# Will this change to a Trainium2 kernel pass its check?

The kernel runs 3 model parts in a row (lintf, moonenc, read2) on the 8 cores of one Trainium2 chip. It is written with Tile and Bass and kept as a source tree under src/, which a build step joins into one file. The check builds it, runs it in the instruction-level simulator with the race detector on, and compares the outputs with a reference. The source before the change passes.

## The change

~~~diff
--- a/src/common/arena.py
+++ b/src/common/arena.py
@@ -79,7 +79,7 @@
     **rows(
         180224,
         ("r_hidT_all", [96, 8, 2, 128], BF), *((f"r_dg{k}", [128, 128], BF) for k in range(8)), ("r_out", [128, 576], BF),
-        ("r_sq", [128, 576], F32), ("r_m", [128, 6], F32), ("r_nm", [128, 6], F32), ("r_al", [128, 6], F32), ("r_s", [128, 6], F32),
+        ("r_m", [128, 6], F32), ("r_nm", [128, 6], F32), ("r_al", [128, 6], F32), ("r_s", [128, 6], F32),
         ("r_l", [128, 6], F32), ("r_ml", [128, 2], F32), ("r_mls", [128, 8, 2], F32), ("r_w", [128, 8], F32), ("r_wl", [128, 8], F32), ("r_fin", [128, 4], F32),
         ("r_y", [128, 576], F32),
     ),
--- a/src/lintf/mlp.py
+++ b/src/lintf/mlp.py
@@ -1,5 +1,5 @@
 from concourse import mybir
-from src.common import exchange, pipe, stream
+from src.common import exchange, pipe, stream, warm
 from src.lintf import config as C
 ACTF = mybir.ActivationFunctionType
 def up(e):
@@ -43,6 +43,8 @@
             n = stream.feed(e, done, loads, n)
             up(e)
             down(e)
+            warm.claim(e, done, 4)
+            warm.fill(e, 4, 8, last=True)
         for k in (0, 1):
             exchange.scatter(cc, sb(f"yr{k}")[:], sb(f"yT{k}")[:], "R p S c t -> S p R c t", slot=k)
     return n
--- a/src/moonenc/handover.py
+++ b/src/moonenc/handover.py
@@ -22,6 +22,6 @@
             evac.table(e, mybir.ActivationFunctionType.Exp).then_inc(s("f_spare"), 1)
             table.claim(e, done, *units, banks=[4, 5])
             table.flips(e, *units, banks=[4, 5])
-            warm.fill(e, 6, 6, last=True)
+            warm.fill(e, 6, 12, last=True)
         layer.gather_features(cc, e)
 
--- a/src/moonenc/layer.py
+++ b/src/moonenc/layer.py
@@ -89,7 +89,7 @@
             if units[1]:
                 table.claim(e, done, *units, banks=[6, 7])
                 table.flips(e, *units, banks=[6, 7])
-            warm.fill(e, 2, 34 if last else 12, last=True)
+            warm.fill(e, 2, 34 if last else 20, last=True)
         if last:
             exchange.gather(cc, got[:], out[:], "R p f -> S p R f")
         else:
--- a/src/read2/down.py
+++ b/src/read2/down.py
@@ -17,15 +17,15 @@
     e.pe.wait_ge(e.sem("d_n"), 4)
     blocks = [(ps[:, c, :], h[:, 128 * c : 128 * c + 128]) for c in range(4)] + [(ps[0:64, 4, :], h[:, 512:576])]
     pipe.transposes(e.pe, blocks, e.sb("ident")[:]).then_inc(e.sem("d_t"), 1)
-    e.act.wait_ge(e.sem("d_t"), 1)
-    e.act.copy(e.sb("r_hT")[:, 0:4, :], ps[:, 0:4, :])
-    e.act.copy(e.sb("r_hT")[0:64, 4, :], ps[0:64, 4, :]).then_inc(e.sem("d_t"), 1)
+    e.dve.wait_ge(e.sem("d_t"), 1)
+    e.dve.tensor_copy(e.sb("r_hT")[:, 0:4, :], ps[:, 0:4, :])
+    e.dve.tensor_copy(e.sb("r_hT")[0:64, 4, :], ps[0:64, 4, :]).then_inc(e.sem("d_t"), 1)
 def run(e):
     s, sb = e.sem, e.sb
     done = {
         (s("d_ps"), 2): [sb("r_hidT_all")[:], sb("r_wd0")[:], sb("r_wd1")[:]],
         (s("d_y"), 2): [e.pairs[0][:], sb("r_x")[:]],
-        (s("d_n"), 4): [sb("r_y")[:], sb("r_sq")[:], sb("r_ss")[:], sb("r_go")[:], sb("power")[:]],
+        (s("d_n"), 4): [sb("r_y")[:], e.pairs[3][:], sb("r_ss")[:], sb("r_go")[:], sb("power")[:]],
         (s("d_t"), 2): [sb("r_h2")[:], sb("r_hT")[:], sb("ident")[:], e.pairs[1][:]],
     }
     with e.tc.tile_critical(name="read_down", done=done):
--- a/src/read2/gate.py
+++ b/src/read2/gate.py
@@ -29,6 +29,7 @@
     e.dve.wait_ge(s, 3)
     e.dve.scalar_tensor_tensor(hid[:], a[:], 0.5, ps[:, 1, :], ALU.mult, ALU.mult).then_inc(s, 1)
     flat = e.bank(2, [96, 2, 128], BF)
+    warm.fill(e, 4, 6)
     e.pe.wait_ge(s, 4)
     pipe.transposes(e.pe, [(flat[:, m, :], hid[:, 96 * m : 96 * m + 96]) for m in (0, 1)], e.sb("ident")[:]).then_inc(s, 1)
     e.act.wait_ge(s, 5)
@@ -37,13 +38,14 @@
     s, sb = e.sem, e.sb
     done = {
         (s("g_in"), 2): [sb("y1_all")[:]],
-        (s("g_n"), 4): [sb("r_x")[:], sb("r_sq")[:], sb("r_ss")[:], sb("r_gm")[:], sb("power")[:]],
+        (s("g_n"), 4): [sb("r_x")[:], e.pairs[3][:], sb("r_ss")[:], sb("r_gm")[:], sb("power")[:]],
         (s("g_t"), 2): [sb("r_h")[:], e.pairs[0][:]],
         (s("g_h"), 6): [sb("r_hT6")[:], sb("r_gu")[:], sb("r_a")[:], sb("r_hid")[:], sb("r_hidT")[:], e.pairs[0][:], e.pairs[1][:]],
         (s("g_zero"), 1): [sb("r_hT")[:]],
     }
     with e.tc.tile_critical(name="read_gate", done=done):
         warm.claim(e, done, 4)
+        warm.fill(e, 4, 15)
         e.pool.memset(sb("r_hT")[64:128, 4, :], 0.0).then_inc(s("g_zero"), 1)
         e.pool.wait_ge(s("g_zero"), 1)
         intake(e)
@@ -51,6 +53,7 @@
             eng.wait_ge(s("g_in"), 2)
         norm.rms(e, sb("r_x")[:], sb("r_h")[:], sb("r_gm")[:], 0, s("g_n"))
         flip(e)
+        warm.fill(e, 4, 4)
         hidden(e)
         warm.fill(e, 4, 14, last=True)
 
--- a/src/read2/norm.py
+++ b/src/read2/norm.py
@@ -3,7 +3,7 @@
 ALU, ACTF = mybir.AluOpType, mybir.ActivationFunctionType
 def rms(e, x, out, gain, k, sem):
     ss, p = e.sb("r_ss")[:, k : k + 1], e.pool
-    e.act.activation(e.sb("r_sq")[:], x, ACTF.Square, accum_out=ss).then_inc(sem, 1)
+    e.act.activation(e.bank(6, [128, 576]), x, ACTF.Square, accum_out=ss).then_inc(sem, 1)
     p.wait_ge(sem, 1)
     p.tensor_scalar(ss, ss, 1.0 / C.WIDTH, C.EPS, ALU.mult, ALU.add).then_inc(sem, 1)
     p.wait_ge(sem, 2)
~~~

## Review

Nothing has been printed so far except the change itself, which adds warm fills, moves the square output from r_sq to PSUM bank 6, and moves two copies in src/read2/down.py from act to dve. This look is to find where warm.claim, warm.fill, warm.py itself and r_sq appear over the whole of src/.

~~~text
$ grep -rnE 'warm|r_sq' src
src/common/warm.py:6:        product.then_inc(e.sem("warm"), 1)
src/common/warm.py:8:    done[(e.sem("warm"), 1)] = [e.sb("ident")[:], e.sb("mask3")[:], *(e.pairs[p][:] for p in sorted({k // 2 for k in banks}))]
src/common/arena.py:82:        ("r_sq", [128, 576], F32), ("r_m", [128, 6], F32), ("r_nm", [128, 6], F32), ("r_al", [128, 6], F32), ("r_s", [128, 6], F32),
src/moonenc/handover.py:2:from src.common import evac, exchange, warm
src/moonenc/handover.py:17:            warm.claim(e, done, 6)
src/moonenc/handover.py:18:            warm.fill(e, 6, 10)
src/moonenc/handover.py:25:            warm.fill(e, 6, 6, last=True)
src/moonenc/layer.py:2:from src.common import evac, exchange, stream, warm
src/moonenc/layer.py:30:            warm.claim(e, done, 2)
src/moonenc/layer.py:45:            warm.fill(e, 2, 3)
src/moonenc/layer.py:51:            warm.fill(e, 2, 8, last=True)
src/moonenc/layer.py:80:            warm.claim(e, done, 2)
src/moonenc/layer.py:81:            warm.fill(e, 2, 4)
src/moonenc/layer.py:85:                warm.fill(e, 2, 10)
src/moonenc/layer.py:92:            warm.fill(e, 2, 34 if last else 12, last=True)
src/read2/down.py:2:from src.common import pipe, warm
src/read2/down.py:28:        (s("d_n"), 4): [sb("r_y")[:], sb("r_sq")[:], sb("r_ss")[:], sb("r_go")[:], sb("power")[:]],
src/read2/down.py:34:        warm.claim(e, done, 4)
src/read2/down.py:35:        warm.fill(e, 4, 14)
src/read2/down.py:38:        warm.fill(e, 4, 4, last=True)
src/read2/norm.py:6:    e.act.activation(e.sb("r_sq")[:], x, ACTF.Square, accum_out=ss).then_inc(sem, 1)
src/read2/readout.py:2:from src.common import pipe, warm
src/read2/readout.py:106:        warm.claim(e, done, 4)
src/read2/readout.py:107:        warm.fill(e, 4, 44, last=True)
src/read2/gate.py:2:from src.common import pipe, warm
src/read2/gate.py:40:        (s("g_n"), 4): [sb("r_x")[:], sb("r_sq")[:], sb("r_ss")[:], sb("r_gm")[:], sb("power")[:]],
src/read2/gate.py:46:        warm.claim(e, done, 4)
src/read2/gate.py:55:        warm.fill(e, 4, 14, last=True)
src/lintf/project.py:2:from src.common import evac, exchange, norms, pipe, stream, warm
src/lintf/project.py:67:            warm.fill(e, 4, 14)
src/lintf/project.py:73:            warm.claim(e, done, 0, 4)
src/lintf/project.py:74:            warm.fill(e, 0, 16, last=True)
src/lintf/front.py:2:from src.common import evac, exchange, stream, warm
src/lintf/front.py:34:        warm.claim(e, done, 7)
src/lintf/front.py:35:        warm.fill(e, 7, 20)
src/lintf/front.py:51:        warm.fill(e, 7, 5)
src/lintf/front.py:72:        warm.fill(e, 7, 10, last=True)
~~~

The grep listed r_sq in arena.py, down.py, gate.py and norm.py, and showed warm.py incrementing one semaphore named warm. This look is to find how claim and fill choose their bank and which products increment the warm semaphore.

~~~text
$ cat -n src/common/warm.py | sed -n '1,30p'
1	def fill(e, bank, n, last=False):
2	    mask = e.sb("mask3")[:].rearrange("p b t -> p (b t)")
3	    for _ in range(n):
4	        product = e.pe.matmul(e.bank(bank, [128, 384]), e.sb("ident")[:], mask, start=True, stop=True)
5	    if last:
6	        product.then_inc(e.sem("warm"), 1)
7	def claim(e, done, *banks):
8	    done[(e.sem("warm"), 1)] = [e.sb("ident")[:], e.sb("mask3")[:], *(e.pairs[p][:] for p in sorted({k // 2 for k in banks}))]
~~~

Fill multiplies ident by mask3 into the given bank, and with last=True its last product alone increments warm; without it none does. This look is to find what up and down in the lintf multilayer section write, which banks they use, and what done declares.

~~~text
$ cat -n src/lintf/mlp.py | sed -n '1,60p'
1	from concourse import mybir
2	from src.common import exchange, pipe, stream
3	from src.lintf import config as C
4	ACTF = mybir.ActivationFunctionType
5	def up(e):
6	    pe, w = e.pe, e.sb("w_mup")
7	    for u in range(8):
8	        n, m = divmod(u, 4)
9	        ps, hT = e.bank(4 + u % 4, [128, 8, 48]), e.sb(f"h2T_a{n}")
10	        if u > 3:
11	            pe.wait_ge(e.sem("m_gelu"), u - 3)
12	        pipe.accumulate(pe, ps, [(w[:, c, m::4], hT[:, :, c, :]) for c in range(C.KC)]).then_inc(e.sem("m_up"), 1)
13	        e.act.wait_ge(e.sem("m_up"), u + 1)
14	        out = e.sb("hidT")[:, m, C.HALF * n : C.HALF * n + C.HALF].rearrange("p (r t) -> p r t", r=8)
15	        e.act.activation(out, ps, ACTF.Gelu_apprx_tanh, bias=e.sb("vec2")[:, C.BUP + m : C.BUP + m + 1]).then_inc(e.sem("m_gelu"), 1)
16	def down(e):
17	    pe, hid, w = e.pe, e.sb("hidT"), e.sb("w_mdown")
18	    for d in range(16):
19	        c, n = divmod(d, 2)
20	        ps = e.bank(d % 4, [128, 384])
21	        pe.wait_ge(e.sem("m_gelu"), 4 * n + 4)
22	        if c > 1:
23	            pe.wait_ge(e.sem(f"m_y{n}"), c - 1)
24	        half = slice(C.HALF * n, C.HALF * n + C.HALF)
25	        pipe.accumulate(pe, ps, [(w[:, m, 128 * c : 128 * c + 128], hid[:, m, half]) for m in range(C.MC)]).then_inc(e.sem("m_dn"), 1)
26	        out, src = e.sb(f"yT{c // 4}")[:, :, c % 4, 48 * n : 48 * n + 48], ps.rearrange("p (s t) -> p s t", s=8)
27	        eng = e.act if n else e.dve
28	        eng.wait_ge(e.sem("m_dn"), d + 1)
29	        (eng.copy(out, src) if n else eng.tensor_copy(out, src)).then_inc(e.sem(f"m_y{n}"), 1)
30	def run(e, loads, n):
31	    s, sb = e.sem, e.sb
32	    done = {
33	        (s("m_up"), 4): [sb("h2T_a0")[:]],
34	        (s("m_up"), 8): [sb("h2T_a1")[:], sb("w_mup")[:]],
35	        (s("m_gelu"), 8): [sb("vec2")[:], e.pairs[2][:], e.pairs[3][:]],
36	        (s("m_y0"), 4): [sb("yT0")[:]], (s("m_y1"), 4): [sb("yT0")[:]],
37	        (s("m_dn"), 16): [sb("hidT")[:], sb("w_mdown")[:]],
38	        (s("m_y0"), 8): [sb("yT1")[:], e.pairs[0][:], e.pairs[1][:]], (s("m_y1"), 8): [sb("yT1")[:], e.pairs[0][:], e.pairs[1][:]],
39	    }
40	    with exchange.meet(e, [sb("yr0"), sb("yr1")], sems=2) as cc:
41	        with e.tc.tile_critical(name="lintf_mlp", done=done):
42	            e.sp.wait_ge(s("m_up"), 1)
43	            n = stream.feed(e, done, loads, n)
44	            up(e)
45	            down(e)
46	        for k in (0, 1):
47	            exchange.scatter(cc, sb(f"yr{k}")[:], sb(f"yT{k}")[:], "R p S c t -> S p R c t", slot=k)
48	    return n
~~~

In mlp.py the added fill follows down, whose PE waits reach m_gelu 8 when n is 1 (line 21). Open hazards: the rewritten row of r_sq, bank 6 against its users, the warm count. Where does arena.py place the row from 180224?

~~~text
$ cat -n src/common/arena.py | sed -n '1,80p'
1	from concourse import mybir
2	BF, F32 = mybir.dt.bfloat16, mybir.dt.float32
3	SIZE = 212480
4	def rows(at, *specs):
5	    out = {}
6	    for name, shape, dtype in specs:
7	        n = 2 if dtype is BF else 4
8	        for d in shape[1:]:
9	            n *= d
10	        out[name] = (at, shape, dtype)
11	        at += n + 31 & ~31
12	    out["end"] = (at, None, None)
13	    return out
14	LINTF_FRONT = rows(
15	    55296,
16	    *((f"x{g}", [128, 2, 1024], BF) for g in range(3)),
17	    *((f"hn{i}", [128, 1024], BF) for i in range(6)),
18	    ("hT", [128, 8, 768], BF),
19	    ("wq", [128, 8, 128], BF), ("wk", [128, 8, 128], BF), ("wv", [128, 8, 128], BF),
20	    ("qz", [128, 2, 768], BF), ("kT", [128, 768], BF), ("vaug", [128, 6, 2, 65], BF),
21	    ("elu0", [128, 2, 256], F32), ("elu1", [128, 2, 256], F32),
22	    ("mixn", [128, 6, 128], BF), ("mixT", [128, 768], BF),
23	    ("in_st", [128, 6, 2, 6], F32), ("in_mv", [128, 6, 2], F32), ("den", [128, 4], F32),
24	)
25	LINTF_SCORES = rows(LINTF_FRONT["hn0"][0], *((f"sT{g}{h}", [128, 1408], BF) for g in range(2) for h in range(2)))
26	LINTF_MID = rows(
27	    116736,
28	    ("w_o", [128, 8, 1024], BF),
29	    ("w_mup", [128, 8, 512], BF), ("w_mdown", [128, 4, 1024], BF),
30	    ("h2T_a0", [128, 8, 8, 48], BF), ("h2T_a1", [128, 8, 8, 48], BF), ("hidT", [128, 4, 768], BF),
31	    ("yT0", [128, 8, 4, 96], BF), ("yT1", [128, 8, 4, 96], BF),
32	    ("yr0", [128, 8, 4, 96], BF), ("yr1", [128, 8, 4, 96], BF),
33	    ("mix_r", [128, 8, 96], BF),
34	    ("x_own", [96, 1024], BF), ("row", [96, 1024], BF), ("xb", [96, 1024], F32), ("res", [96, 1024], F32),
35	    ("h2n", [96, 1024], BF), ("h2T", [128, 2, 8, 48], BF),
36	)
37	LINTF_OUT = rows(LINTF_MID["h2n"][0], ("y0", [96, 1024], BF))
38	MOON_W = {
39	    **rows(116736, ("mw_up", [128, 4, 1664], BF), ("m_bdown", [96, 2, 416], BF), ("mw_qkv", [104, 4, 3, 52], BF)),
40	    **rows(133120, ("mw_o", [52, 8, 416], BF)),
41	    **rows(149504, ("mw_down", [128, 13, 416], BF)),
42	}
43	MOON = rows(
44	    161792,
45	    ("m_n", [96, 416], BF), ("m_hT", [104, 4, 96], BF), ("m_hT_all", [104, 4, 768], BF),
46	    ("m_qk", [128, 6, 2, 52], BF), ("m_rot", [128, 8, 3, 2, 16], F32),
47	    ("m_qkT", [128, 2, 768], BF), ("m_vaug", [128, 6, 53], BF), ("m_negm", [128, 6], BF), ("m_inv", [128, 6], F32), ("m_max", [128, 6, 2], F32),
48	    ("r_gm", [128, 576], BF), ("r_go", [128, 576], BF),
49	)
50	MOON_LATE = rows(
51	    180224,
52	    *((f"m_pT{k}", [128, 768], BF) for k in range(3)),
53	    ("m_mixn", [128, 6, 52], BF), ("m_mixT", [52, 768], BF), ("m_mix_r", [52, 8, 96], BF),
54	    ("m_hid", [128, 13, 96], BF), ("m_h2T", [128, 4, 96], BF),
55	)
56	MOON_X = rows(192512, ("m_x", [96, 416], F32), ("m_xb", [96, 416], F32))
57	MOON_OUT = rows(161792 + 832 + 768, ("y1_all", [96, 8, 416], BF), ("m_y", [96, 416], BF))
58	TABLE = {
59	    **rows(0, *((f"tab{k}", [128, 4, 576], BF) for k in range(12))),
60	    **rows(55296, *((f"tabT{k}", [128, 5, 512], BF) for k in range(12))),
61	}
62	READ_W = {
63	    **rows(139776, ("r_wd1", [96, 8, 576], BF)),
64	    **rows(196096, ("r_wd0", [96, 8, 576], BF)),
65	    **rows(133120, ("r_gu", [96, 6, 2, 192], BF)),
66	}
67	READ = {
68	    **rows(
69	        170880,
70	        ("r_x", [128, 576], BF), ("r_h", [128, 576], BF), ("r_hT6", [96, 6, 128], BF), ("r_a", [128, 192], F32),
71	        ("r_hid", [128, 192], BF), ("r_hidT", [96, 2, 128], BF), ("r_ss", [128, 2], F32),
72	    ),
73	    **rows(
74	        116736,
75	        *((f"r_p{k}", [128, 1024], BF) for k in range(2)), *((f"r_pT{k}", [128, 8, 128], BF) for k in range(2)),
76	        ("r_acc", [128, 576], F32), ("r_h2", [128, 576], BF), ("r_hT", [128, 5, 128], BF),
77	    ),
78	    **rows(149504, ("r_o", [128, 8, 576], BF), ("r_send", [128, 576], BF)),
79	    **rows(
80	        180224,
~~~

Line 82 puts r_sq between r_out and r_m, so removing it moves r_m to r_y down by 2304 bytes (576 times 4), onto rows of MOON_LATE also starting at 180224. This look is to find which lines define bank, pairs and sb, and how a tile gets its place.

~~~text
$ grep -rnE 'def |class |PLAN|pairs|release|alloc' src/common
src/common/warm.py:1:def fill(e, bank, n, last=False):
src/common/warm.py:7:def claim(e, done, *banks):
src/common/warm.py:8:    done[(e.sem("warm"), 1)] = [e.sb("ident")[:], e.sb("mask3")[:], *(e.pairs[p][:] for p in sorted({k // 2 for k in banks}))]
src/common/arena.py:4:def rows(at, *specs):
src/common/arena.py:97:PLAN = {}
src/common/arena.py:99:    PLAN.update({k: v for k, v in part.items() if k != "end"})
src/common/arena.py:101:def psum(nc):
src/common/arena.py:102:    return [nc.alloc_psum_tensor(f"pair{k}", [128, 2, 512], F32) for k in range(4)]
src/common/pipe.py:1:def accumulate(pe, out, pairs, begun=None):
src/common/pipe.py:2:    pairs = list(pairs)
src/common/pipe.py:3:    for k, (lhsT, rhs) in enumerate(pairs):
src/common/pipe.py:4:        last = pe.matmul(out, lhsT, rhs, start=k == 0, stop=k == len(pairs) - 1)
src/common/pipe.py:8:def transposes(pe, blocks, ident):
src/common/stream.py:2:def feed(e, done, loads, first, queue=None):
src/common/stream.py:9:def section(e, loads, first, label, queue=None):
src/common/evac.py:3:def affine_v(v, out, src, gain, bias):
src/common/evac.py:5:def affine_a(a, out, src, gain, bias):
src/common/evac.py:7:def table(e, func):
src/common/consts.py:3:def build(e):
src/common/consts.py:13:def moon(e):
src/common/consts.py:20:def table(e):
src/common/env.py:2:class Env:
src/common/env.py:3:    def __init__(self, tc, ins, outs):
src/common/env.py:8:        self.pairs = arena.psum(nc)
src/common/env.py:9:    def sb(self, name):
src/common/env.py:11:            offset, shape, dtype = arena.PLAN[name]
src/common/env.py:12:            self.placed[name] = self.nc.alloc_sbuf_tensor_at(name, shape, dtype, offset=self.base + offset)
src/common/env.py:14:    def sem(self, name):
src/common/env.py:17:            self.sems[name] = self.tc.alloc_semaphore(name)
src/common/env.py:19:    def bank(self, k, shape, dtype=arena.F32):
src/common/env.py:20:        pair = self.pairs[k // 2][:] if dtype is arena.F32 else self.pairs[k // 2][:].bitcast(dtype)
src/common/exchange.py:2:def meet(e, outs, sems=1, stream=None):
src/common/exchange.py:4:def gather(cc, out, src, pattern, slot=0):
src/common/exchange.py:7:def scatter(cc, out, src, pattern, slot=0, block=False):
src/common/norms.py:3:def moments(v, x, st, mv, sem, n):
src/common/norms.py:11:def rstd(pool, mv, eps, power, sem, n):
src/common/norms.py:16:def normalize(eng, out, x, mv):
~~~

The grep showed that sb places tiles by fixed offset at env.py line 12. This look is to find how bank cuts a [128, 576] view out of a pair, and how semaphores are numbered.

~~~text
$ cat -n src/common/env.py | sed -n '1,40p'
1	from src.common import arena, sems
2	class Env:
3	    def __init__(self, tc, ins, outs):
4	        self.tc, self.nc, self.ins, self.outs = tc, tc.nc, ins, outs
5	        nc = tc.nc
6	        self.pe, self.act, self.dve, self.pool, self.sp = nc.tensor, nc.scalar, nc.vector, nc.gpsimd, nc.sync
7	        self.base, self.placed, self.sems = nc.sbuf_base + 31 & ~31, {}, {}
8	        self.pairs = arena.psum(nc)
9	    def sb(self, name):
10	        if name not in self.placed:
11	            offset, shape, dtype = arena.PLAN[name]
12	            self.placed[name] = self.nc.alloc_sbuf_tensor_at(name, shape, dtype, offset=self.base + offset)
13	        return self.placed[name]
14	    def sem(self, name):
15	        name = sems.OF.get(name, name)
16	        if name not in self.sems:
17	            self.sems[name] = self.tc.alloc_semaphore(name)
18	        return self.sems[name]
19	    def bank(self, k, shape, dtype=arena.F32):
20	        pair = self.pairs[k // 2][:] if dtype is arena.F32 else self.pairs[k // 2][:].bitcast(dtype)
21	        n = 1
22	        for d in shape[1:]:
23	            n *= d
24	        flat = pair.rearrange("p b f -> p (b f)")
25	        start = (k % 2) * (flat.shape[1] // 2)
26	        ap = flat[: shape[0], start : start + n]
27	        if len(shape) == 2:
28	            return ap
29	        names = "abcd"[: len(shape) - 1]
30	        return ap.rearrange(f"p ({' '.join(names)}) -> p {' '.join(names)}", **dict(zip(names, shape[1:])))
~~~

Bank cuts columns from the flat pair, so bank 6 with 576 F32 columns spans 2304 bytes, past the 512 columns of one bank, into bank 7; semaphore names pass through sems.OF. This look is to find which names share one semaphore with warm, g_n, d_n, d_t and m_dn.

~~~text
$ cat -n src/common/sems.py | sed -n '1,60p'
1	SHARED = {
2	    "pe0": "in_tp o_ps m_up f_ps a_qkv b_o d_ps s_l e_ps",
3	    "pe1": "in_qk_ps o_tp m_dn a_qk_tp b_up s_t",
4	    "pe2": "in_v_ps a_s b_dn s_o",
5	    "pe3": "in_s_ps a_sT",
6	    "pe4": "in_mix a_mix",
7	    "pe5": "in_mix_tp a_mix_tp u_ps",
8	    "dve0": "in_ln o_hn f_y a_rot b_y d_y s_m e_dg",
9	    "dve1": "in_hT_v o_hT0 m_y0 a_qkT1 s_acc e_out1",
10	    "dve5": "in_v a_mixT1",
11	    "dve2": "in_qk a_max",
12	    "dve3": "in_mixn a_mixn",
13	    "dve4": "in_hn s_sum",
14	    "act0": "in_hT_a o_hT1 m_gelu a_qkT0 b_hid s_p e_out0",
15	    "act1": "in_elu m_y1 a_p s_al",
16	    "act2": "in_mixT a_mixT0 s_pT",
17	    "act4": "a_cp u_ev",
18	    "act3": "o_spare f_spare a_spare b_spare",
19	    "pool0": "in_vec o_xb",
20	    "pool1": "in_xb o_vec b_xb",
21	    "pool2": "in_rstd",
22	    "chain0": "o_ln f_ln b_ln g_n d_n e_c",
23	    "chain1": "g_h d_t",
24	}
25	OF = {name: shared for shared, names in SHARED.items() for name in names.split()}
~~~

Names share semaphores across sections: g_n with d_n in chain0, g_h with d_t in chain1; warm appears in none of the groups of lines 2 to 23. This look is to find what rms does after the square: who waits on it, which order its four increments have, and whether the square output in PSUM has any reader.

~~~text
$ cat -n src/read2/norm.py | sed -n '1,30p'
1	from concourse import mybir
2	from src.read2 import config as C
3	ALU, ACTF = mybir.AluOpType, mybir.ActivationFunctionType
4	def rms(e, x, out, gain, k, sem):
5	    ss, p = e.sb("r_ss")[:, k : k + 1], e.pool
6	    e.act.activation(e.sb("r_sq")[:], x, ACTF.Square, accum_out=ss).then_inc(sem, 1)
7	    p.wait_ge(sem, 1)
8	    p.tensor_scalar(ss, ss, 1.0 / C.WIDTH, C.EPS, ALU.mult, ALU.add).then_inc(sem, 1)
9	    p.wait_ge(sem, 2)
10	    p.tensor_tensor(ss, ss, e.sb("power")[:], ALU.pow).then_inc(sem, 1)
11	    e.dve.wait_ge(sem, 3)
12	    e.dve.scalar_tensor_tensor(out, x, ss, gain, ALU.mult, ALU.mult).then_inc(sem, 1)
~~~

In norm.py the square output has no reader inside rms; Pool waits on its increment and then on its own, and DVE on count 3. By arithmetic from 180224, the row after r_out starts at 187520, so the moved rows overlap m_mix_r and m_hid. This read is to find how layer.block and layer.attention order the fills, the table flips on banks 6 and 7 and the waits before them.

~~~text
$ cat -n src/moonenc/layer.py | sed -n '5,84p'
5	ACTF = mybir.ActivationFunctionType
6	def attention(e, loads, n, units):
7	    s, sb, tiles = e.sem, e.sb, C.TILES
8	    done = {
9	        (s("a_qkv"), 2): [sb("m_hT_all")[:], sb("mw_qkv")[:]],
10	        (s("a_rot"), 4): [sb("m_rot")[:], sb("m_cos")[:], sb("m_sin")[:]],
11	        (s("a_qk_tp"), 2): [sb("m_qk")[:]],
12	        (s("a_qkT0"), 1): [], (s("a_qkT1"), 1): [], (s("a_s"), 2 * tiles): [],
13	        (s("a_max"), 3 * tiles): [e.pairs[0][:], sb("m_max")[:]],
14	        (s("a_sT"), tiles): [sb("m_qkT")[:], sb("m_negm")[:]],
15	        (s("a_p"), tiles): [e.pairs[1][:], e.pairs[2][:]],
16	        (s("a_mix"), tiles): [sb("m_vaug")[:], *(sb(f"m_pT{k}")[:] for k in range(3))],
17	        (s("a_mixn"), 4): [sb("m_inv")[:]],
18	        (s("a_mix_tp"), 2): [sb("m_mixn")[:]],
19	        (s("a_cp"), 2): [],
20	        (s("a_mixT0"), 1): [sb("m_mixT")[:], e.pairs[3][:]], (s("a_mixT1"), 1): [sb("m_mixT")[:], e.pairs[3][:]],
21	        (s("a_spare"), 1): [sb("spare")[:], sb("power")[:]],
22	    }
23	    with exchange.meet(e, [sb("m_mix_r")]) as cc:
24	        with e.tc.tile_critical(name="moon_attend", done=done):
25	            e.sp.wait_ge(s("a_qkv"), 2)
26	            n = stream.feed(e, done, loads, n)
27	            for b in (0, 1):
28	                qkv.project(e, b)
29	                qkv.rotate(e, b)
30	            warm.claim(e, done, 2)
31	            qkv.flip(e, 0)
32	            qkv.flip(e, 1)
33	            attend.rowmax(e, 0)
34	            for j in range(tiles):
35	                if j + 1 < tiles:
36	                    attend.rowmax(e, j + 1)
37	                attend.weights(e, j)
38	                if j == 5:
39	                    attend.divide(e, 0)
40	                if j > 0:
41	                    attend.mix(e, j - 1)
42	            attend.turn(e, 0)
43	            attend.mix(e, 5)
44	            attend.divide(e, 1)
45	            warm.fill(e, 2, 3)
46	            attend.turn(e, 1)
47	            evac.table(e, ACTF.Gelu_apprx_tanh).then_inc(s("a_spare"), 1)
48	            if units[1]:
49	                table.claim(e, done, *units, banks=[0, 1])
50	                table.flips(e, *units, banks=[0, 1])
51	            warm.fill(e, 2, 8, last=True)
52	        exchange.scatter(cc, sb("m_mix_r")[:], sb("m_mixT")[:], "R p (S t) -> S p R t", block=True)
53	    return n
54	def block(e, layer, x, loads, n, mid, units):
55	    s, sb, last = e.sem, e.sb, layer == C.LAYERS - 1
56	    out = sb("m_y") if last else sb("m_x")
57	    got = sb("y1_all") if last else sb("m_hT_all")
58	    chain = 8 if last else 15
59	    done = {
60	        (s("b_o"), 1): [sb("m_mix_r")[:], sb("mw_o")[:]],
61	        (s("b_ln"), chain): [x[:], sb("m_st")[:], sb("m_mv")[:], sb("m_n")[:], sb("m_gm")[:], e.pairs[0][:]],
62	        (s("b_xb"), 1): [sb("m_bdown")[:]],
63	        (s("b_up"), 3): [sb("mw_up")[:], sb("m_h2T")[:]],
64	        (s("b_hid"), 3): [e.pairs[1][:], e.pairs[2][:]],
65	        (s("b_dn"), 1): [sb("m_hid")[:], sb("mw_down")[:]],
66	        (s("b_y"), 1): [sb("m_xb")[:], sb("m_x")[:], out[:], e.pairs[2][:]],
67	    }
68	    done[(s("b_spare"), 1)] = [sb("spare")[:], sb("power")[:]]
69	    if not last:
70	        done[(s("b_ln"), chain)] += [sb("m_x")[:], sb("m_ga")[:], sb("m_hT")[:]]
71	    with exchange.meet(e, [got]) as cc:
72	        with e.tc.tile_critical(name="moon_block", done=done):
73	            e.sp.wait_ge(s("b_o"), 1)
74	            n = stream.feed(e, done, loads, n)
75	            mlp.project(e, x[:, 0:416])
76	            table.claim(e, done, *mid, banks=[6, 7], act_only=True)
77	            table.flips_on_act(e, mid[0], 0, mid[1], banks=[6, 7])
78	            norm.to_features(e, sb("m_x")[:], sb("m_h2T")[:104], sb("m_gm")[:, layer, :], 1, s("b_ln"), 1)
79	            mlp.carry(e, layer)
80	            warm.claim(e, done, 2)
81	            warm.fill(e, 2, 4)
82	            mlp.up(e)
83	            mlp.down(e, out[:])
84	            if not last:
~~~

Layer.py shows m_mix_r ends under b_o in line 60, and lines 76 and 77 flip tables on banks 6 and 7 in each block, before gate reaches bank 6. This look is to find in all of src/ where claim, flips and flips_on_act are defined, and which names carry u_ps and u_ev.

~~~text
$ grep -rnE 'def (claim|flips|flips_on_act)|u_ps"|u_ev"|import .*table' src
src/common/warm.py:7:def claim(e, done, *banks):
src/common/sems.py:7:    "pe5": "in_mix_tp a_mix_tp u_ps",
src/common/sems.py:17:    "act4": "a_cp u_ev",
src/moonenc/handover.py:5:from src.read2 import table
src/moonenc/layer.py:4:from src.read2 import table
src/read2/table.py:14:def claim(e, done, first, count, banks, act_only=False):
src/read2/table.py:19:        done[(s("u_ps"), count)] = [e.sb("ident")[:], *(e.sb(f"tab{k}")[:] for k in pieces)]
src/read2/table.py:20:        done[(s("u_ev"), count)] = kept
src/read2/table.py:25:def flips(e, first, count, banks):
src/read2/table.py:37:def flips_on_act(e, first, start, count, banks):
src/read2/table.py:42:            e.pe.wait_ge(s("u_ev"), k - ring + 1)
src/read2/table.py:43:        pipe.transposes(e.pe, blocks, e.sb("ident")[:]).then_inc(s("u_ps"), 1)
src/read2/table.py:44:        e.act.wait_ge(s("u_ps"), k + 1)
src/read2/table.py:47:        last.then_inc(s("u_ev"), 1)
src/lintf/project.py:5:from src.read2 import table
~~~

The grep showed claim at line 14 and the flips at lines 25 and 37 of src/read2/table.py, with u_ps and u_ev as keys of done at lines 19 and 20. This look is to find which counts and which engines free the claimed pairs, and which engine evacuates bank 6.

~~~text
$ cat -n src/read2/table.py | sed -n '1,50p'
1	from src.common import pipe
2	from src.common.arena import BF
3	UNITS = 30
4	def _unit(e, q, bank):
5	    g, u = divmod(q, 5)
6	    if u < 4:
7	        k, c = 2 * g + u // 2, 2 * (u % 2)
8	        ps = e.bank(bank, [128, 2, 512], BF)
9	        blocks = [(ps[:, n, 128 * b : 128 * b + 128], e.sb(f"tab{k}")[:, b, 128 * (c + n) : 128 * (c + n) + 128]) for n in (0, 1) for b in range(4)]
10	        return blocks, [(e.sb(f"tabT{k}")[:, c : c + 2, :], ps)]
11	    ps = e.bank(bank, [64, 2, 512], BF)
12	    blocks = [(ps[:, n, 128 * b : 128 * b + 128], e.sb(f"tab{2 * g + n}")[:, b, 512:576]) for n in (0, 1) for b in range(4)]
13	    return blocks, [(e.sb(f"tabT{2 * g + n}")[0:64, 4, :], ps[:, n, :]) for n in (0, 1)]
14	def claim(e, done, first, count, banks, act_only=False):
15	    s = e.sem
16	    pieces = sorted({2 * (q // 5) + n for q in range(first, first + count) for n in ((q % 5) // 2,) * (q % 5 < 4) + (0, 1) * (q % 5 == 4)})
17	    kept = [*(e.pairs[p][:] for p in sorted({k // 2 for k in banks})), *(e.sb(f"tabT{k}")[:] for k in pieces)]
18	    if act_only:
19	        done[(s("u_ps"), count)] = [e.sb("ident")[:], *(e.sb(f"tab{k}")[:] for k in pieces)]
20	        done[(s("u_ev"), count)] = kept
21	    else:
22	        done[(s("t_ps"), count)] = [e.sb("ident")[:], *(e.sb(f"tab{k}")[:] for k in pieces)]
23	        for b in (0, 1):
24	            done[(s(f"t_ev{b}"), (count + 1 - b) // 2)] = kept
25	def flips(e, first, count, banks):
26	    s, ring = e.sem, len(banks)
27	    for k in range(count):
28	        blocks, moves = _unit(e, first + k, banks[k % ring])
29	        if k >= ring:
30	            e.pe.wait_ge(s(f"t_ev{k % 2}"), (k - ring) // 2 + 1)
31	        pipe.transposes(e.pe, blocks, e.sb("ident")[:]).then_inc(s("t_ps"), 1)
32	        eng = e.act if k % 2 else e.dve
33	        eng.wait_ge(s("t_ps"), k + 1)
34	        for out, src in moves:
35	            last = eng.copy(out, src) if k % 2 else eng.tensor_copy(out, src)
36	        last.then_inc(s(f"t_ev{k % 2}"), 1)
37	def flips_on_act(e, first, start, count, banks):
38	    s, ring = e.sem, len(banks)
39	    for k in range(start, start + count):
40	        blocks, moves = _unit(e, first + k, banks[k % ring])
41	        if k >= ring:
42	            e.pe.wait_ge(s("u_ev"), k - ring + 1)
43	        pipe.transposes(e.pe, blocks, e.sb("ident")[:]).then_inc(s("u_ps"), 1)
44	        e.act.wait_ge(s("u_ps"), k + 1)
45	        for out, src in moves:
46	            last = e.act.copy(out, src)
47	        last.then_inc(s("u_ev"), 1)
~~~

Table.py frees pair 3 under u_ev and t_ev after the DVE and ACT copies, so those keys cover the evacuations before gate's square. This look is to find what readout uses of pair 3, r_hT and the moved tiles.

~~~text
$ cat -n src/read2/readout.py | sed -n '1,80p'
1	from concourse import mybir
2	from src.common import pipe, warm
3	from src.common.arena import BF
4	from src.read2 import config as C
5	ALU, ACTF, AX = mybir.AluOpType, mybir.ActivationFunctionType, mybir.AxisListType
6	LAST = C.GROUPS - 1
7	def _max(e, g):
8	    return e.sb("r_ml")[:, 0:1] if g == LAST else e.sb("r_m")[:, g : g + 1]
9	def logits(e, g):
10	    if g > 1:
11	        e.pe.wait_ge(e.sem("s_p"), g - 1)
12	    for n in (0, 1):
13	        ps, tabT, hT = e.bank(2 * (g % 2) + n, [128, 512]), e.sb(f"tabT{2 * g + n}"), e.sb("r_hT")
14	        last = pipe.accumulate(e.pe, ps, [(hT[:, c, :], tabT[:, c, :]) for c in range(5)])
15	    last.then_inc(e.sem("s_l"), 1)
16	def weights(e, g):
17	    v, a, s, m, nm = e.dve, e.act, e.sem("s_m"), _max(e, g), e.sb("r_nm")[:, g : g + 1]
18	    ps, own = e.bank(2 * (g % 2), [128, 1024]), e.sb("r_fin")[:, 0:1]
19	    v.wait_ge(e.sem("s_l"), g + 1)
20	    v.tensor_reduce(own if g else m, ps, AX.X, ALU.max).then_inc(s, 1)
21	    v.wait_ge(s, 3 * g + 1)
22	    if g:
23	        v.tensor_tensor(m, own, _max(e, g - 1), ALU.max).then_inc(s, 1)
24	    else:
25	        v.tensor_copy(e.sb("r_fin")[:, 1:2], m).then_inc(s, 1)
26	    v.wait_ge(s, 3 * g + 2)
27	    v.tensor_scalar_mul(nm, m, -1.0).then_inc(s, 1)
28	    a.wait_ge(s, 3 * g + 3)
29	    if g > 1:
30	        a.wait_ge(e.sem("s_t"), g - 1)
31	    a.activation(e.sb(f"r_p{g % 2}")[:], ps, ACTF.Exp, bias=nm, accum_out=e.sb("r_s")[:, g : g + 1]).then_inc(e.sem("s_p"), 1)
32	    if g:
33	        a.activation(e.sb("r_al")[:, g : g + 1], _max(e, g - 1), ACTF.Exp, bias=nm).then_inc(e.sem("s_al"), 1)
34	def total(e, g):
35	    v, l, s = e.dve, e.sb("r_l"), e.sem("s_sum")
36	    out, own = e.sb("r_ml")[:, 1:2] if g == LAST else l[:, g : g + 1], e.sb("r_s")[:, g : g + 1]
37	    v.wait_ge(e.sem("s_p"), g + 1)
38	    if g:
39	        v.wait_ge(e.sem("s_al"), g)
40	        v.wait_ge(s, g)
41	        v.scalar_tensor_tensor(out, l[:, g - 1 : g], e.sb("r_al")[:, g : g + 1], own, ALU.mult, ALU.add).then_inc(s, 1)
42	    else:
43	        v.tensor_copy(out, own).then_inc(s, 1)
44	def turn(e, g):
45	    ps, p = e.bank(4 + g % 2, [128, 8, 128], BF), e.sb(f"r_p{g % 2}")
46	    e.pe.wait_ge(e.sem("s_p"), g + 1)
47	    if g > 1:
48	        e.pe.wait_ge(e.sem("s_pT"), g - 1)
49	    pipe.transposes(e.pe, [(ps[:, b, :], p[:, 128 * b : 128 * b + 128]) for b in range(8)], e.sb("ident")[:]).then_inc(e.sem("s_t"), 1)
50	    e.act.wait_ge(e.sem("s_t"), g + 1)
51	    if g > 1:
52	        e.act.wait_ge(e.sem("s_o"), g - 1)
53	    e.act.copy(e.sb(f"r_pT{g % 2}")[:], ps).then_inc(e.sem("s_pT"), 1)
54	def gather(e, g):
55	    e.pe.wait_ge(e.sem("s_pT"), g + 1)
56	    if g:
57	        e.pe.wait_ge(e.sem("s_acc"), 2 * g)
58	    halves = [e.bank(6 + n, [128, C.HALF]) for n in (0, 1)]
59	    for b in range(8):
60	        for n in (0, 1):
61	            rows = e.sb(f"tab{2 * g + b // 4}")[:, b % 4, C.HALF * n : C.HALF * n + C.HALF]
62	            last = e.pe.matmul(halves[n], e.sb(f"r_pT{g % 2}")[:, b, :], rows, start=b == 0, stop=b == 7)
63	    last.then_inc(e.sem("s_o"), 1)
64	def add(e, g):
65	    v, acc, s = e.dve, e.sb("r_acc"), e.sem("s_acc")
66	    out = e.sb("r_send") if g == LAST else acc
67	    v.wait_ge(e.sem("s_o"), g + 1)
68	    if g:
69	        v.wait_ge(s, 2 * g)
70	    for n in (0, 1):
71	        ps, cols = e.bank(6 + n, [128, C.HALF]), slice(C.HALF * n, C.HALF * n + C.HALF)
72	        if g:
73	            v.scalar_tensor_tensor(out[:, cols], acc[:, cols], e.sb("r_al")[:, g : g + 1], ps, ALU.mult, ALU.add).then_inc(s, 1)
74	        else:
75	            v.tensor_copy(out[:, cols], ps).then_inc(s, 1)
76	def section(e):
77	    s, sb, n = e.sem, e.sb, C.GROUPS
78	    done = {
79	        (s("s_sum"), n): [sb("r_ml")[:], sb("r_l")[:], sb("r_s")[:]],
80	        (s("s_l"), n): [sb("r_hT")[:], *(sb(f"tabT{k}")[:] for k in range(12))],
~~~

Readout's PE reads r_hT and writes pair 3 halves, and those accesses come after Tile's wait on d_t and d_n; PE logic in the section orders itself by s_ semaphores. Still open: an ACT write running from bank 6 into bank 7. Does the changed kernel pass the check?

## Verdict

1. The change moves rms's discarded square from r_sq to pair 3, shifts r_m to r_y down 2304 bytes (576 times 4), lengthens or adds fills, and moves the r_hT copies to DVE.
2. Pair 3: layer.py lines 76 and 90 claim it under u_ev and t_ev (table.py lines 20 and 24). Now g_n 4 and d_n 4 list it, and Pool's wait on count 1 orders the square before count 4. Readout's PE therefore waits for d_n; gate and down fill bank 4, in pair 2.
3. Moved rows: from 187520 they share bytes with m_mix_r, m_hid and yr1. b_o and b_dn release the first two.
4. lintf mlp fill: PE has waited for m_gelu 8 (mlp.py line 21), so the ACT reads of bank 4 are over; the claim adds pair 2 under warm 1, incremented once. warm shares no name in sems.py.
5. Copies: DVE waits d_t 1 from PE and raises d_t to 2; the done list uses 2 as before.
6. The greatest risk is the ACT write of 2304 bytes across banks 6 and 7. It fits the pair of 1024 columns. A refusal is not excluded; likely accepted.

Forecast: passes.

## The check

~~~text
tile_stack_lintf_moonenc_read2.py: 38 modules, 1356 lines
Relative error of output 0 in the simulator: 3.109e-03
Relative error of output 1 in the simulator: 3.564e-03
Relative error of output 2 in the simulator: 8.972e-03
1 passed
~~~

## What the pass rests on

The run passed, with errors of 3.109e-03, 3.564e-03 and 8.972e-03, so the ACT write across banks 6 and 7 was accepted; the output does not show what the handshake waits for. The added fill in src/lintf/mlp.py shares bank 4 with up, and only its place after down orders it there. Does moving the claim and fill ahead of down make the check report a conflict on pair 2?

The added fill writes bank 4 on PE, the bank from which ACT reads the product of unit 4 in up (mlp.py lines 9 and 15). In up, PE waits at most for m_gelu 4, at unit 7, which covers units 0 to 3. The wait for m_gelu 8 comes in down, at line 21 for n equal to 1. With the fill ahead of down, nothing in the body orders it after the ACT read of unit 4, so the race detector should report PE against ACT on bank 4.

~~~diff
--- a/src/lintf/mlp.py
+++ b/src/lintf/mlp.py
@@ -42,9 +42,9 @@
             e.sp.wait_ge(s("m_up"), 1)
             n = stream.feed(e, done, loads, n)
             up(e)
-            down(e)
             warm.claim(e, done, 4)
             warm.fill(e, 4, 8, last=True)
+            down(e)
         for k in (0, 1):
             exchange.scatter(cc, sb(f"yr{k}")[:], sb(f"yT{k}")[:], "R p S c t -> S p R c t", slot=k)
     return n
~~~

A data race: the race detector stops the run in lintf_mlp, likely as RaceCondition or a PSUM bank conflict, between a PE matmul of fill into bank 4 and the ACT Gelu read of unit 4.

~~~text
tile_stack_lintf_moonenc_read2.py: 38 modules, 1356 lines
E   concourse.bass_interp.WorkerRaceCondition: Worker process crashed during simulation: 1 (exit code 1), 2 (exit code 1), 3 (exit code 1), 4 (exit code 1), 5 (exit code 1), 6 (exit code 1), 7 (exit code 1), 8 (exit code 1)
E   Worker 1 raised bass_rust.PsumBankConflict: PSUM bank conflict (core 0): PE WRITE(pair2) and the earlier Activation READ(pair2) both use PSUM bank 4, partitions 0-31, and nothing orders them: the earlier instruction is Activation instruction #49 and engine PE is only synchronized with Activation instructions through #48. Two engines may not access one 2048-byte PSUM bank within the same 32-partition quadrant at the same time, reads included and whether or not their bytes overlap (here partitions 0-127 on Activation and 0-127 on PE): the bank is one single-ported RAM per partition and the hardware does not arbitrate. On trn2 the NEFF runs to completion and NRT reports TRAINIUM_NC_ERROR_TYPE_PSUM_COLLISION (NRT_EXEC_COMPLETED_WITH_ERR, code 1004), a colliding read can return corrupted data and a colliding Activation or DVE write is mostly dropped; measured for every pairing of a PE write, an Activation read or write and a DVE read or write in one block, clean across quadrants and across banks. Order the two with a semaphore wait, or put them on different banks. (neuron-cc's schedul
E   Prior Instruction I-1015 : ACT Activation wait:S[pe0]>=10 out=[dt.bfloat16@timed_kernel/hidT_939_set+384:[[3072, 128], [1, 384]]] in=[dt.float32@pair2_set:[[1024, 128], [1, 384]], dt.float32@timed_kernel/vec2_755_set+16:[[20, 128], [1, 1]], 1, 0] func=ActivationFunctionType.Gelu_apprx_tanh  update:S[act0]++1 layer=timed_kernel
E   Current Instruction I-1049 :  PE Matmult out=[dt.float32@pair2_set:[[1024, 128], [1, 384]]] in=[dt.bfloat16@timed_kernel/mask3_97_set:[[384, 128], [1, 384]], dt.bfloat16@timed_kernel/ident_96_set:[[128, 128], [1, 128]]] start_tensor_calc=True stop_tensor_calc=True tile_size=(128, 128) tile_position=(0, 0)  layer=timed_kernel
E   Prior READ AP: PhysicalAccessPattern(ap=[[1024, 128], [1, 384]], offset=0, dtype=dt.float32, dynamic_ap_info=None, memref='pair2', memsetref='pair2_set', shape_register=None, bass_ap=None)
E   Current WRITE AP: PhysicalAccessPattern(ap=[[1024, 128], [1, 384]], offset=0, dtype=dt.float32, dynamic_ap_info=None, memref='pair2', memsetref='pair2_set', shape_register=None, bass_ap=None)
E   Prior Instruction Traceback:
E     File "test_sim_stack_lintf_moonenc_read2.py", line 1161, in test_tile_stack_lintf_moonenc_read2
E       _rtest()
E     File "test_sim_stack_lintf_moonenc_read2.py", line 867, in test_tile_stack_lintf_moonenc_read2
E       _ret = tile_stack_lintf_moonenc_read2_kernel(tc, ins, outs)
E     File "src/main.py:8, in tile_stack_lintf_moonenc_read2_kernel
E       schedule__run(tc, ins, outs)
E     File "src/schedule.py:21, in schedule__run
E       n = lintf_mlp__run(e, [*moonenc_plan__up(ins, 0), *moonenc_plan__bias(ins), *moonenc_plan__qkv(ins, 0), *table[2:6]], n)
E     File "src/lintf/mlp.py:44, in lintf_mlp__run
E       lintf_mlp__up(e)
E     File "src/lintf/mlp.py:15, in lintf_mlp__up
E       e.act.activation(out, ps, lintf_mlp__ACTF.Gelu_apprx_tanh, bias=e.sb("vec2")[:, lintf_config__BUP + m : lintf_config__BUP + m + 1]).then_inc(e.sem("m_gelu"), 1)
E   Current Instruction Traceback:
E     File "test_sim_stack_lintf_moonenc_read2.py", line 1161, in test_tile_stack_lintf_moonenc_read2
E       _rtest()
E     File "test_sim_stack_lintf_moonenc_read2.py", line 867, in test_tile_stack_lintf_moonenc_read2
E       _ret = tile_stack_lintf_moonenc_read2_kernel(tc, ins, outs)
E     File "src/main.py:8, in tile_stack_lintf_moonenc_read2_kernel
E       schedule__run(tc, ins, outs)
E     File "src/schedule.py:21, in schedule__run
E       n = lintf_mlp__run(e, [*moonenc_plan__up(ins, 0), *moonenc_plan__bias(ins), *moonenc_plan__qkv(ins, 0), *table[2:6]], n)
E     File "src/lintf/mlp.py:46, in lintf_mlp__run
E       common_warm__fill(e, 4, 8, last=True)
E     File "src/common/warm.py:4, in common_warm__fill
E       product = e.pe.matmul(e.bank(bank, [128, 384]), e.sb("ident")[:], mask, start=True, stop=True)
E   (The other workers' errors are in this exception's `raised`, and on stderr.)
1 failed
~~~

## Why

The added fill in src/lintf/mlp.py has PE write bank 4, from which ACT reads unit 4 of up. It stands after down, where PE waits for m_gelu 8 (line 21), so that read has been counted. The changed kernel passed; with claim and fill moved ahead of down, the run failed with PsumBankConflict between fill's PE matmul and ACT's Gelu read on bank 4: the read was Activation instruction #49, and PE was synchronized only through #48. The runs isolate this order alone; the square in pair 3, the moved rows, the DVE copies and the other fills passed together, untested singly.

In these runs of lintf_mlp, a PE write into a bank that ACT's Gelu had read held where PE first waited for that read's m_gelu increment, and failed where its wait stopped short.

Read before the verdict: src/common/warm.py:1-30, src/lintf/mlp.py:1-60, src/common/arena.py:1-80, src/common/env.py:1-40, src/common/sems.py:1-60, src/read2/norm.py:1-30, src/moonenc/layer.py:5-84, src/read2/table.py:1-50, src/read2/readout.py:1-80.
